# Will this change to a Trainium2 kernel pass its check?

The kernel runs 3 model parts in a row (beit, qwen317, starcoder3) on the 8 cores of one Trainium2 chip. It is written with Tile and Bass and kept as a source tree under src/, which a build step joins into one file. The check builds it, runs it in the instruction-level simulator with the race detector on, and compares the outputs with a reference. The source before the change passes.

## The change

~~~diff
--- a/src/beit/attn.py
+++ b/src/beit/attn.py
@@ -9,7 +9,7 @@
     return (s["a_pa"], (u + 1) // 4) if u % 4 == 3 else (s["a_pd"], u + 1 - (u + 1) // 4)
 def pe(k):
     nc, s, p, pT, v = k.nc.tensor, k.sem, k.sb("b_p"), k.sb("b_pT"), k.sb("b_v")
-    clock.spin(k, 3, 6)
+    clock.spin(k, 3, 3)
     nc.wait_ge(s["l_z"], 2)
     nc.wait_ge(s["l_qe"], 3 * TILES)
     nc.wait_ge(s["l_ve"], TILES)
--- a/src/beit/ln1.py
+++ b/src/beit/ln1.py
@@ -1,13 +1,13 @@
 from src.beit import fold, load
 from src.beit.config import FT, TILES
-from src.common import clock, consts, stream
+from src.common import clock, stream
 from src.common.counts import ROOT_LN1, STAT_LN1
 from src.common.kit import ACT, ADD, MUL, SUB
 SEMS = ("l_z", "l_st", "l_hn", "l_tr", "l_ev", "l_qk", "l_v", "l_qe", "l_ve")
 def dve(k):
     nc, s = k.nc.vector, k.sem
     x, bn, mv = k.sb("b_x"), k.sb("b_bn"), k.sb("b_mv")
-    for i in range(TILES + 4):
+    for i in range(TILES + 3):
         if i < TILES:
             stream.landed(k, nc, load.X[i])
             for c in range(2):
@@ -19,15 +19,12 @@
             normalize(k, 0)
         if 2 <= i <= TILES:
             normalize(k, i - 1)
+        if i == 2:
+            fold.bias_dve(k)
         if i == 3:
-            fold.bias_dve(k)
-        if i == 4:
             fold.value_dve(k)
-        if i == TILES + 3:
-            consts.vecs_dve(k, 1)
-            consts.vecs_dve(k, 2)
-        if i >= 4:
-            n = i - 4
+        if i >= 3:
+            n = i - 3
             nc.wait_ge(s["l_v"], n + 1)
             if n == 0:
                 nc.wait_ge(s["w_d"], 5)
@@ -48,12 +45,12 @@
         if i < TILES:
             nc.wait_ge(s["stat"], STAT_LN1 + i + 1)
             nc.activation(k.sb("b_rs")[:, i : i + 1], k.sb("b_mv")[:, i, 1:2], ACT.Sqrt, bias=k.sb("eps6")[:]).then_inc(s["root"], 1)
+        if i != 1 and i <= TILES:
+            n = max(i - 1, 0)
+            nc.wait_ge(s["l_tr"], n + 1)
+            nc.activation(hT[:, :, n * 128 : (n + 1) * 128], k.bank_bf(n % 2).rearrange("p (j t) -> p j t", j=FT), ACT.Copy).then_inc(s["l_ev"], 1)
         if i == 0:
             fold.scale_act(k)
-        if 2 <= i <= TILES + 1:
-            n = i - 2
-            nc.wait_ge(s["l_tr"], n + 1)
-            nc.activation(hT[:, :, n * 128 : (n + 1) * 128], k.bank_bf(n % 2).rearrange("p (j t) -> p j t", j=FT), ACT.Copy).then_inc(s["l_ev"], 1)
         if i >= 3:
             n = i - 3
             ps, at = k.bank(4 + n % 2), slice(n * 128, (n + 1) * 128)
@@ -77,13 +74,8 @@
         if i == 0:
             fold.bias_pe(k)
             clock.spin(k, 2, 4)
-        if i == 3:
+        if i == 2:
             fold.value_pe(k)
-        if i == TILES:
-            nc.wait_ge(s["w_d"], 5)
-            consts.pe(k, 1)
-            consts.pe(k, 2)
-            clock.spin(k, 3, 4)
         if i >= 1:
             n = i - 1
             if n == 0:
--- a/src/beit/load.py
+++ b/src/beit/load.py
@@ -2,15 +2,20 @@
 from src.beit.config import ORDER, SLOT, TILES
 from src.common.consts import VECS, column
 from src.common.kit import ADD, MUL
-WQKV, BV, SMALL, TOEP, WO, WUP, WDOWN, END = 1, 8, 9, 16, 17, 19, 20, 21
-X = (0, 4, 5, 6, 7)
+WQKV, BV, TOEP, WO, WUP, SMALL, WDOWN, END = 2, 8, 9, 10, 12, 13, 20, 21
+X = (0, 1, 5, 6, 7)
 SEMS = ("b_pre", "b_ga")
 def first_loads(k):
     x, wq = k.ins["beit_x"], k.sb("b_wqkv")
     tiles = [(k.sb("b_x")[:, i, :], x[i * 128 : (i + 1) * 128, :], None) for i in range(TILES)]
     weights = [(wq[:, n, :, :], by_eight(k.ins[f"beit_w_{name}"][:, :]), None) for n, name in enumerate(("q", "k", "v"))]
-    out = tiles[:1] + weights + tiles[1:]
+    out = tiles[:2] + weights + tiles[2:]
     out.append((k.sb("b_bv")[:], k.ins["beit_b_v"][:].partition_broadcast(128), None))
+    bias = k.ins["beit_pos_bias"]
+    out.append((k.sb("b_toep")[:], bass.AP(bias[:, :].tensor, 0, [[1, 128], [1279, 2], [1, 1152]]), None))
+    wo = rows(k, "beit_w_o")
+    out += [(k.sb("b_wo")[:, j : j + 4, :], wo[:, j : j + 4, :], None) for j in (0, 4)]
+    out.append((k.sb("b_wup")[:], rows(k, "beit_w_up"), None))
     assert len(out) == SMALL
     return out
 def loads(k, pid):
@@ -19,11 +24,6 @@
     for i in ORDER:
         a = SLOT[i]
         out.append((k.sb("b_xown")[a * 16 : (a + 1) * 16, :], x[bass.ds(pid * 16 + i * 128, 16), :], None))
-    bias = k.ins["beit_pos_bias"]
-    out.append((k.sb("b_toep")[:], bass.AP(bias[:, :].tensor, 0, [[1, 128], [1279, 2], [1, 1152]]), None))
-    wo = rows(k, "beit_w_o")
-    out += [(k.sb("b_wo")[:, j : j + 4, :], wo[:, j : j + 4, :], None) for j in (0, 4)]
-    out.append((k.sb("b_wup")[:], rows(k, "beit_w_up"), None))
     out.append((k.sb("b_wdown")[:], rows(k, "beit_w_down"), (("l_qe", 3 * TILES), ("l_ve", TILES))))
     assert len(out) == END - SMALL
     return out
--- a/src/common/counts.py
+++ b/src/common/counts.py
@@ -1,4 +1,4 @@
-SEMS = ("root", "flip", "stat", "sent", "first_sent", "end1", "end2", "end3", "end4", "end5")
+SEMS = ("root", "flip", "stat", "sent", "first_sent", "end2", "end3", "end4", "end5")
 ROOT_LN1, ROOT_LN2, ROOT_QIN, ROOT_QK, ROOT_QMLP, ROOT_STAR = 0, 5, 6, 8, 10, 12
 STAT_LN1, STAT_LN2, STAT_QMLP, STAT_STAR = 0, 5, 6, 8
 
--- a/src/main.py
+++ b/src/main.py
@@ -48,21 +48,20 @@
         k.y0_all = nc.dram_tensor("y0_all", [640, 1024], BF)
         k.y1_all = nc.dram_tensor("y1_all", [256, 2048], BF)
         k.sem = sems.take(tc, LOCAL, REMOTE)
-        used = [n for n in plan.tensors if n not in (*second.FIRST_USED, *third.FIRST_USED, *fourth.FIRST_USED)]
-        end1, end2, end3, end4, end5 = (k.sem[f"end{n}"] for n in (1, 2, 3, 4, 5))
-        with tc.tile_critical(name="attention", done={(end1, 1): k.memory(used)}):
+        used = [n for n in plan.tensors if n not in (*third.FIRST_USED, *fourth.FIRST_USED)]
+        end2, end3, end4, end5 = (k.sem[f"end{n}"] for n in (2, 3, 4, 5))
+        with tc.tile_critical(name="layers", done={(end2, 1): k.memory(used), (end2, 2): [k.y0_all[:, :], k.y1_all[:, :]]}):
             first.sp(k)
+            second.sp(k)
             first.pe(k)
+            second.pe(k)
             first.act(k)
+            second.act(k)
             first.dve(k)
+            second.dve(k)
             first.pool(k)
+            second.pool(k)
         rank = nc.partition_id([mybir.EngineType.SP, mybir.EngineType.Activation])
-        with tc.tile_critical(name="hidden", done={(end2, 1): k.memory(second.USED), (end2, 2): [k.y0_all[:, :], k.y1_all[:, :]]}):
-            second.sp(k)
-            second.pe(k)
-            second.act(k)
-            second.dve(k)
-            second.pool(k)
         with tc.If(rank == 0):
             nc.sync.dma_start(out=outs[0][:, :], in_=k.y0_all[:, :], max_dma_last_dim=1024)
             nc.sync.dma_start(out=outs[1][:, :], in_=k.y1_all[:, :], max_dma_last_dim=1024)
--- a/src/qwen/load.py
+++ b/src/qwen/load.py
@@ -1,23 +1,23 @@
 from src.beit.load import END as BEIT_END, rows
 from src.common.kit import MUL
 WQ = BEIT_END
-WGU = WQ + 1
+WKV = WQ + 1
+WGU = WKV + 2
 WO = WGU + 4
-WKV = WO + 1
-WGU2 = WKV + 2
+WGU2 = WO + 1
 WDOWN = WGU2 + 2
 END = WDOWN + 6
 GATE_UP = (WGU, WGU + 1, WGU + 2, WGU + 3, WGU2, WGU2 + 1)
-SEMS = ("q_small_in",)
+SEMS = ("q_small_in", "q_gain")
 def loads(k):
     mixed, normed, handed, joined = (("a_in", 80),), (("h_in1", 16),), (("y_in1", 16), ("ss_in1", 16)), (("h2_in0", 16),)
     def projection(name, lo, n, credits):
         return k.sb("q_wqkv")[:, :, lo : lo + n], rows(k, f"qwen317_w_{name}"), credits
     def gate_up(c, n, credits):
         return k.sb("q_wgu")[:, c, :, n * 256 : (n + 1) * 256], rows(k, f"qwen317_w_{('gate', 'up')[n]}")[:, :, c * 256 : (c + 1) * 256], credits
-    out = [projection("q", 0, 256, None), gate_up(0, 0, None), gate_up(0, 1, None), gate_up(1, 0, mixed), gate_up(1, 1, mixed),
-           (k.sb("q_wo")[:], rows(k, "qwen317_w_o"), normed), projection("k", 256, 128, normed), projection("v", 384, 128, normed),
-           gate_up(2, 0, handed), gate_up(2, 1, handed)]
+    out = [projection("q", 0, 256, None), projection("k", 256, 128, None), projection("v", 384, 128, None), gate_up(0, 0, None),
+           gate_up(0, 1, mixed), gate_up(1, 0, mixed), gate_up(1, 1, mixed), (k.sb("q_wo")[:], rows(k, "qwen317_w_o"), mixed),
+           gate_up(2, 0, normed), gate_up(2, 1, normed)]
     down = rows(k, "qwen317_w_down")
     out += [(k.sb("q_wdown")[:, m, :], down[:, m, :], handed if m < 3 else joined) for m in range(6)]
     assert len(out) == END - WQ
@@ -27,11 +27,17 @@
     for n, name in enumerate(("cos", "sin")):
         k.nc.sync.dma_start(out=k.sb("q_cs")[:, :, n, :], in_=k.ins[f"qwen317_{name}"][:, :].rearrange("(a p) c -> p a c", p=128)).then_inc(s, 16)
     for n, name in enumerate(("qn", "kn")):
-        k.nc.sync.dma_start(out=k.sb("q_gn")[:, n, :], in_=k.ins[f"qwen317_g_{name}"][:].partition_broadcast(128)).then_inc(s, 16)
+        k.nc.sync.dma_start(out=k.sb("q_gnrow")[0:1, n * 128 : (n + 1) * 128], in_=k.ins[f"qwen317_g_{name}"][:].unsqueeze(0)).then_inc(s, 16)
+def gains_pe(k):
+    k.nc.tensor.wait_ge(k.sem["q_small_in"], 64)
+    k.nc.tensor.matmul(k.bank(6)[:, 0:256], k.sb("ones")[0:1, :], k.sb("q_gnrow")[0:1, :], start=True, stop=True).then_inc(k.sem["q_gain"], 1)
+def gains_dve(k):
+    k.nc.vector.wait_ge(k.sem["q_gain"], 1)
+    k.nc.vector.tensor_copy(k.sb("q_gn")[:].rearrange("p n c -> p (n c)"), k.bank(6)[:, 0:256]).then_inc(k.sem["q_gain"], 1)
 def tables_pool(k):
     nc, cs, gn, tab = k.nc.gpsimd, k.sb("q_cs"), k.sb("q_gn"), k.sb("q_tab")
     nc.wait_ge(k.sem["o_d"], 13)
-    nc.wait_ge(k.sem["q_small_in"], 64)
+    nc.wait_ge(k.sem["q_gain"], 2)
     for t in range(4):
         half = slice(0, 64) if t in (0, 3) else slice(64, 128)
         for n, heads in enumerate((slice(0, 2), slice(2, 3))):
--- a/src/qwen/plan.py
+++ b/src/qwen/plan.py
@@ -13,6 +13,7 @@
     assert end <= ACTS + 40_960
     attn3, end = stack(ACTS + 45_568, ("b_hg", (128, 2, 256), BF), ("q_mixT", (128, 2, 2, 128), BF))
     attn4, end = stack(ACTS + 49_152, ("q_tab", (128, 2, 4, 3, 64), F32))
+    gains, _ = stack(ACTS + 56_064, ("q_gnrow", (1, 256), BF))
     recv, end = stack(W1 + 35_328, ("q_recv_o", (128, 2, 2048), BF))
     assert end == W2
     recv2, _ = stack(W2, ("q_recv", (128, 2, 2048), BF))
@@ -25,5 +26,5 @@
                       *mlp.ROWS, ("r_sq", (128, 2, 256), F32), ("r_g", (128, 2, 384), F32), ("r_tok", (128, 2, 64), F32), ("r_rs", (128, 2, 16), F32),
                       ("s_mom", (128, 2, 48), F32), ("s_h", (128, 2, 384), BF))
     assert end <= ACTS + 58_880, end - ACTS
-    return weights + early + attn + attn2 + attn3 + attn4 + recv + recv2 + wide + turned + inputs + tok + part + acts
+    return weights + early + attn + attn2 + attn3 + attn4 + gains + recv + recv2 + wide + turned + inputs + tok + part + acts
 
--- a/src/sections/first.py
+++ b/src/sections/first.py
@@ -17,6 +17,9 @@
     clock.spin(k, 2, 3)
     b_ln1.pe(k)
     b_attn.pe(k)
+    consts.pe(k, 1)
+    consts.pe(k, 2)
+    q_load.gains_pe(k)
     b_oproj.pe(k)
     b_mlp.up_pe(k)
     for a in range(5):
@@ -77,9 +80,12 @@
     consts.dve(k)
     b_ln1.zeros_dve(k)
     b_ln1.dve(k)
+    b_attn.dve(k)
+    consts.vecs_dve(k, 1)
+    consts.vecs_dve(k, 2)
     consts.dve_late(k)
     b_load.small_dve(k)
-    b_attn.dve(k)
+    q_load.gains_dve(k)
     b_oproj.dve(k)
     for a in range(5):
         b_mlp.down_dve(k, a)
@@ -111,8 +117,8 @@
 def pool(k):
     consts.pool(k)
     b_fold.scale_pool(k)
+    b_attn.pool(k)
     b_oproj.residual_pool(k)
-    b_attn.pool(k)
     b_oproj.pool(k)
     q_load.tables_pool(k)
     for a in range(5):
@@ -130,10 +136,7 @@
     stream.issue(k, b_load.first_loads(k), 0)
     consts.loads(k, k.nc.sync, 1)
     consts.loads(k, k.nc.sync, 2)
+    q_load.small_sp(k)
     stream.issue(k, b_load.loads(k, k.nc.sync.partition_id()), b_load.SMALL)
-    q_load.small_sp(k)
     stream.issue(k, q_load.loads(k), b_load.END, b_load.END)
-    for name, count in (("x_o", 8), ("t_a", 9), ("x_d", 3), ("x_ed", 4), ("x_ea", 4), ("h2_in0", 16)):
-        k.nc.sync.wait_ge(k.sem[name], count)
-    k.nc.sync.nop().then_inc(k.sem["end1"], 1)
 
--- a/src/sections/second.py
+++ b/src/sections/second.py
@@ -6,9 +6,6 @@
 from src.star import mlp as s_mlp
 from src.star import norm as s_norm
 Q, S = q_mlp.M, s_mlp.M
-FIRST_USED = ("q_hx0", "q_hx1", "m_tok", "s_hx0", "s_hx1", "s_bup", "q_recv", "q_y1T", "q_y1", "m_hid", "m_silu", "s_mom", "s_t", "s_h", "s_h_all", "s_wup", "s_wdown", "s_bd", "s_res", "s_part", "s_recv", "s_xa", "s_xb", "s_xr")
-USED = (*FIRST_USED, "b_y0", "ident", "pick", "ones", "ones32", "twos32", "eps5", "eps6", "warm", "vecs2", "b_y0T", "q_recv_o", "q_h2T", "q_h2_all", "q_wgu", "q_wdown", "q_part", "q_x1T",
-        "r_sq", "r_g", "r_tok", "r_rs")
 def pe(k):
     q_mlp.up_pe(k, 0, lambda: q_oproj.sum_pe(k, 1))
     q_oproj.square_pe(k, 1)
~~~

## Review

Which banks do consts.pe and vecs_dve use, and what do they wait for?

~~~text
$ cat -n src/common/consts.py | sed -n '1,80p'
1	from concourse import mybir
2	from src.common.kit import ADD, BF, F32, FREE
3	PACKS = (
4	    (("beit_b_q", 1), ("beit_b_k", 1)),
5	    (("beit_g_m", 8), ("beit_b_m", 8), ("beit_b_up", 4), ("beit_b_down", 8), ("beit_ls_m", 8)),
6	    (("qwen317_g_a", 16), ("qwen317_g_m", 16), ("starcoder3_g_m", 24), ("starcoder3_b_m", 24), ("starcoder3_b_up", 6)),
7	)
8	WIDTH = tuple(sum(n for _, n in pack) for pack in PACKS)
9	SEMS = ("c_pool", "c_d", "c_v0", "c_v1", "c_v2", "c_p")
10	VECS = (7, 8, 9)
11	PLACE = ((3, 600), (2, 0), (2, 64))
12	MASKED = -1e30
13	def rows():
14	    return [("ident", (128, 128), BF), ("flip", (128, 128), BF), ("pick", (128, 16), BF), ("spread", (128, 240), BF), ("ident32", (128, 128), F32), ("ones", (128, 128), BF),
15	            *((f"vecs{p}", (128, w), F32) for p, w in enumerate(WIDTH)),
16	            ("mask", (128, 128), BF), ("warm", (128, 8), F32), ("ones32", (128, 1), F32), ("twos32", (128, 1), F32), ("eps6", (128, 1), F32), ("eps5", (128, 1), F32)]
17	def column(k, name, j, n=1):
18	    for p, pack in enumerate(PACKS):
19	        at = 0
20	        for other, count in pack:
21	            if other == name:
22	                return k.sb(f"vecs{p}")[:, at + j : at + j + n]
23	            at += count
24	    raise KeyError(name)
25	def loads(k, engine, p):
26	    at = 0
27	    for name, n in PACKS[p]:
28	        src = k.ins[name][:].rearrange("(j f) -> j f", f=128)
29	        engine.dma_start(out=k.sb(f"vec_rows{p}")[at : at + n, :], in_=src).then_inc(k.sem[f"c_v{p}"], 16)
30	        at += n
31	def pool(k):
32	    nc, s = k.nc.gpsimd, k.sem["c_pool"]
33	    for name in ("ident", "flip", "mask"):
34	        nc.memset(k.sb(name)[:], 0.0).then_inc(s, 1)
35	    differ, least = mybir.AluOpType.not_equal, mybir.AluOpType.is_ge
36	    for n, (name, step, base, op, fill) in enumerate((("ident", -1, 0, differ, 1.0), ("flip", 1, -127, differ, 1.0), ("mask", -1, 0, least, MASKED))):
37	        t = k.sb(name)[:]
38	        nc.wait_ge(s, n + 1)
39	        nc.affine_select(out=t, in_=t, pattern=[[step, 128]], compare_op=op, fill=fill, base=base, channel_multiplier=1).then_inc(s, 1)
40	def dve(k):
41	    nc, s = k.nc.vector, k.sem
42	    for name, value in (("eps6", 1e-6), ("eps5", 1e-5), ("ones", 1.0), ("ones32", 1.0), ("twos32", 2.0), ("spread", 0.0)):
43	        nc.memset(k.sb(name)[:], value).then_inc(s["c_d"], 1)
44	def turned(k, p):
45	    return k.bank_bf(PLACE[p][0])[:, PLACE[p][1] : PLACE[p][1] + WIDTH[p]]
46	def vecs_dve(k, p):
47	    k.nc.vector.wait_ge(k.sem["c_p"], 3 if p else 1)
48	    k.nc.vector.tensor_copy(k.sb(f"vecs{p}")[:], turned(k, p)).then_inc(k.sem["c_d"], 1)
49	def dve_late(k):
50	    nc, s, ident = k.nc.vector, k.sem, k.sb("ident")
51	    nc.wait_ge(s["c_pool"], 4)
52	    nc.tensor_copy(k.sb("ident32")[:], ident[:]).then_inc(s["c_d"], 1)
53	    with k.nc.allow_low_precision("sums of zeros and one 1 are exact"):
54	        nc.tensor_reduce(k.sb("pick")[:], ident[:].rearrange("p (r q) -> p q r", q=16), axis=FREE, op=ADD).then_inc(s["c_d"], 1)
55	    nc.wait_ge(s["c_d"], 11)
56	    nc.tensor_copy(k.sb("spread")[:, 112:128], k.sb("pick")[:]).then_inc(s["c_d"], 1)
57	def pe(k, p):
58	    nc, s, n = k.nc.tensor, k.sem, WIDTH[p]
59	    nc.wait_ge(s["c_pool"], 4)
60	    nc.wait_ge(s[f"c_v{p}"], 16 * len(PACKS[p]))
61	    nc.transpose(turned(k, p), k.sb(f"vec_rows{p}")[0:n, :], k.sb("ident")[0:n, 0:n]).then_inc(s["c_p"], 1)
~~~

What order do the tensor and scalar engines run the sections in before the change, in src/sections/first.py?

~~~text
$ cat -n src/sections/first.py | sed -n '1,80p'
1	from src.beit import attn as b_attn
2	from src.beit import fold as b_fold
3	from src.beit import ln1 as b_ln1
4	from src.beit import load as b_load
5	from src.beit import mlp as b_mlp
6	from src.beit import oproj as b_oproj
7	from src.beit import tail as b_tail
8	from src.common import clock, consts, stream
9	from src.qwen import attn as q_attn
10	from src.qwen import load as q_load
11	from src.qwen import oproj as q_oproj
12	from src.qwen import qkv as q_qkv
13	def pe(k):
14	    k.nc.tensor.wait_ge(k.sem["c_pool"], 4)
15	    clock.spin(k, 3, 6)
16	    consts.pe(k, 0)
17	    clock.spin(k, 2, 3)
18	    b_ln1.pe(k)
19	    b_attn.pe(k)
20	    b_oproj.pe(k)
21	    b_mlp.up_pe(k)
22	    for a in range(5):
23	        b_mlp.down_pe(k, a)
24	        if a in (2, 3):
25	            b_tail.reduce_pe(k, a - 2)
26	        if a in (3, 4):
27	            b_tail.square_pe(k, a - 3)
28	    q_qkv.pe(k, 0, 0, 16)
29	    for a in (2, 3, 4):
30	        b_tail.reduce_pe(k, a)
31	    q_qkv.pe(k, 1, 0, 8)
32	    q_attn.turn_pe(k, 0)
33	    q_qkv.pe(k, 1, 8, 12)
34	    q_attn.scores_pe(k, 0)
35	    q_qkv.pe(k, 1, 12, 16)
36	    q_attn.weights_pe(k, 0)
37	    q_attn.mix_pe(k, 0)
38	    q_oproj.pe(k, 0, 0, 2)
39	    q_attn.turn_pe(k, 1)
40	    q_oproj.pe(k, 0, 2, 4)
41	    q_attn.scores_pe(k, 1)
42	    q_attn.weights_pe(k, 1)
43	    q_attn.mix_pe(k, 1)
44	    q_oproj.sum_pe(k, 0)
45	    q_oproj.pe(k, 1, 0, 2)
46	    q_oproj.square_pe(k, 0)
47	    q_oproj.pe(k, 1, 2, 4)
48	    for a in range(5):
49	        b_tail.rows_pe(k, a)
50	def act(k):
51	    b_load.gains(k, k.nc.scalar)
52	    consts.loads(k, k.nc.scalar, 0)
53	    b_ln1.act(k)
54	    b_attn.act(k)
55	    b_oproj.act(k)
56	    b_mlp.up_act(k)
57	    for a in range(5):
58	        b_mlp.down_act(k, a)
59	        if a in (2, 3):
60	            b_tail.square_act(k, a - 2)
61	        if a in (3, 4):
62	            b_tail.square_out(k, a - 3)
63	    k.warm("Sqrt", 5)
64	    q_qkv.root_act(k, 0)
65	    q_qkv.root_act(k, 1)
66	    q_qkv.empty_act(k, 0)
67	    q_attn.soft_act(k, 0)
68	    q_qkv.empty_act(k, 1)
69	    q_oproj.empty_act(k, 0)
70	    q_attn.soft_act(k, 1)
71	    k.warm("Sqrt", 2)
72	    q_oproj.rows_act(k, 0)
73	    q_oproj.empty_act(k, 1)
74	    for a in range(5):
75	        b_tail.rows_act(k, a)
76	def dve(k):
77	    consts.dve(k)
78	    b_ln1.zeros_dve(k)
79	    b_ln1.dve(k)
80	    consts.dve_late(k)
~~~

The remaining part of src/sections/first.py holds the vector, pool and sync streams. Which calls stand ahead of and behind the moved consts.vecs_dve, b_attn.pool, small_sp and the removed end1 waits?

~~~text
$ cat -n src/sections/first.py | sed -n '80,145p'
80	    consts.dve_late(k)
81	    b_load.small_dve(k)
82	    b_attn.dve(k)
83	    b_oproj.dve(k)
84	    for a in range(5):
85	        b_mlp.down_dve(k, a)
86	        if a in (2, 3):
87	            b_tail.reduce_dve(k, a - 2)
88	            b_tail.gain_dve(k, a - 2)
89	    q_qkv.order_dve(k, 0)
90	    q_qkv.order_dve(k, 1)
91	    q_qkv.root_dve(k, 0)
92	    q_qkv.root_dve(k, 1)
93	    q_qkv.rotate_dve(k, 0)
94	    q_attn.turn_dve(k, 0)
95	    q_attn.soft_dve(k, 0)
96	    for a in (2, 3, 4):
97	        b_tail.reduce_dve(k, a)
98	    q_attn.norm_dve(k, 0)
99	    q_attn.weights_dve(k, 0)
100	    q_attn.mix_dve(k, 0)
101	    q_qkv.rotate_dve(k, 1)
102	    q_oproj.empty_dve(k, 0)
103	    q_attn.turn_dve(k, 1)
104	    q_attn.soft_dve(k, 1)
105	    q_attn.norm_dve(k, 1)
106	    q_attn.weights_dve(k, 1)
107	    q_attn.mix_dve(k, 1)
108	    q_oproj.rows_dve(k, 0)
109	    q_oproj.norm_dve(k, 0)
110	    q_oproj.empty_dve(k, 1)
111	def pool(k):
112	    consts.pool(k)
113	    b_fold.scale_pool(k)
114	    b_oproj.residual_pool(k)
115	    b_attn.pool(k)
116	    b_oproj.pool(k)
117	    q_load.tables_pool(k)
118	    for a in range(5):
119	        b_mlp.down_pool(k, a)
120	        if a in (2, 3):
121	            b_tail.early_pool(k, a - 2)
122	        if a in (3, 4):
123	            b_tail.square_pool(k, a - 3)
124	    q_qkv.value_pool(k, 0)
125	    q_qkv.value_pool(k, 1)
126	    q_oproj.empty_pool(k, 0)
127	    q_oproj.norm_pool(k, 0)
128	    q_oproj.empty_pool(k, 1)
129	def sp(k):
130	    stream.issue(k, b_load.first_loads(k), 0)
131	    consts.loads(k, k.nc.sync, 1)
132	    consts.loads(k, k.nc.sync, 2)
133	    stream.issue(k, b_load.loads(k, k.nc.sync.partition_id()), b_load.SMALL)
134	    q_load.small_sp(k)
135	    stream.issue(k, q_load.loads(k), b_load.END, b_load.END)
136	    for name, count in (("x_o", 8), ("t_a", 9), ("x_d", 3), ("x_ed", 4), ("x_ea", 4), ("h2_in0", 16)):
137	        k.nc.sync.wait_ge(k.sem[name], count)
138	    k.nc.sync.nop().then_inc(k.sem["end1"], 1)
~~~

The functions of src/beit/attn.py come after those of ln1 on the tensor, scalar and vector engines. Which banks does attention use, and what does its vector part wait for?

~~~text
$ cat -n src/beit/attn.py | sed -n '1,80p'
1	from src.beit import load
2	from src.beit.config import ORDER, TILES
3	from src.common import clock, exchange, stream
4	from src.common.kit import ACT, FREE, MAX
5	UNITS, DEPTH = 2 * TILES, 3
6	SEMS = ("a_s", "a_max", "a_exp", "a_rec", "a_pt", "a_pd", "a_pa", "a_av", "a_mix", "a_sent")
7	REMOTE = ("a_in",)
8	def emptied(s, u):
9	    return (s["a_pa"], (u + 1) // 4) if u % 4 == 3 else (s["a_pd"], u + 1 - (u + 1) // 4)
10	def pe(k):
11	    nc, s, p, pT, v = k.nc.tensor, k.sem, k.sb("b_p"), k.sb("b_pT"), k.sb("b_v")
12	    clock.spin(k, 3, 6)
13	    nc.wait_ge(s["l_z"], 2)
14	    nc.wait_ge(s["l_qe"], 3 * TILES)
15	    nc.wait_ge(s["l_ve"], TILES)
16	    stream.landed(k, nc, load.TOEP)
17	    for u in range(DEPTH):
18	        scores(k, u)
19	    for u in range(UNITS):
20	        nc.wait_ge(s["a_exp"], u + 1)
21	        if u:
22	            nc.wait_ge(*emptied(s, u - 1))
23	        for c in range(TILES):
24	            tr = nc.transpose(k.bank_bf(6)[:, c * 128 : (c + 1) * 128], p[:, u % DEPTH, c * 128 : (c + 1) * 128], k.sb("ident")[:])
25	        tr.then_inc(s["a_pt"], 1)
26	        if u + DEPTH < UNITS:
27	            scores(k, u + DEPTH)
28	        nc.wait_ge(*emptied(s, u))
29	        if u:
30	            nc.wait_ge(s["a_mix"], u)
31	        head = u % 2 * 64
32	        for c in range(TILES):
33	            mm = nc.matmul(k.bank(7)[:, 0:64], pT[:, u % 2, c * 128 : (c + 1) * 128], v[:, c, head : head + 64], start=c == 0, stop=c == TILES - 1)
34	        mm.then_inc(s["a_av"], 1)
35	def scores(k, u):
36	    nc, i, head = k.nc.tensor, ORDER[u // 2], u % 2
37	    ps, u0 = banks(k, u), 512 - 128 * i
38	    for lo, hi in ((0, 512), (512, 640)):
39	        nc.matmul(ps[:, lo:hi], k.sb("flip")[:], k.sb("b_toep")[:, head, u0 + lo : u0 + hi], start=True, stop=False)
40	        mm = nc.matmul(ps[:, lo:hi], k.sb("b_qT")[:, head, i * 128 : (i + 1) * 128], k.sb("b_kT")[:, lo:hi], start=False, stop=True)
41	    mm.then_inc(k.sem["a_s"], 1)
42	def banks(k, u):
43	    return k.bank(2 * (u % DEPTH), 2)
44	def dve(k):
45	    nc, s = k.nc.vector, k.sem
46	    for u in range(-2, UNITS):
47	        if u + 2 < UNITS:
48	            n = u + 2
49	            nc.wait_ge(s["a_s"], n + 1)
50	            nc.tensor_reduce(k.sb("b_nmax")[:, n : n + 1], banks(k, n)[:, 0:640], axis=FREE, op=MAX, negate=True).then_inc(s["a_max"], 1)
51	        if u >= 0:
52	            nc.wait_ge(s["a_exp"], u + 1)
53	            nc.reciprocal(k.sb("b_rec")[:, u : u + 1], k.sb("b_sum")[:, u : u + 1]).then_inc(s["a_rec"], 1)
54	            if u % 4 != 3:
55	                nc.wait_ge(s["a_pt"], u + 1)
56	                if u >= 2:
57	                    nc.wait_ge(s["a_av"], u - 1)
58	                nc.tensor_copy(k.sb("b_pT")[:, u % 2, :], k.bank_bf(6)[:, 0:640]).then_inc(s["a_pd"], 1)
59	def act(k):
60	    nc, s = k.nc.scalar, k.sem
61	    for u in range(UNITS + 2):
62	        if u < UNITS:
63	            nc.wait_ge(s["a_max"], u + 1)
64	            if u >= DEPTH:
65	                nc.wait_ge(s["a_pt"], u - DEPTH + 1)
66	            nc.activation(k.sb("b_p")[:, u % DEPTH, :], banks(k, u)[:, 0:640], ACT.Exp, bias=k.sb("b_nmax")[:, u : u + 1],
67	                          accum_out=k.sb("b_sum")[:, u : u + 1]).then_inc(s["a_exp"], 1)
68	        if 1 <= u <= UNITS and u % 4 == 0:
69	            n = u - 1
70	            nc.wait_ge(s["a_pt"], n + 1)
71	            nc.wait_ge(s["a_av"], n - 1)
72	            nc.activation(k.sb("b_pT")[:, 1, :], k.bank_bf(6)[:, 0:640], ACT.Copy).then_inc(s["a_pa"], 1)
73	        if u >= 2:
74	            n = u - 2
75	            nc.wait_ge(s["a_av"], n + 1)
76	            nc.wait_ge(s["a_rec"], n + 1)
77	            nc.activation(k.sb("b_mix")[:, n // 2, n % 2 * 64 : n % 2 * 64 + 64], k.bank(7)[:, 0:64], ACT.Copy,
78	                          scale=k.sb("b_rec")[:, n : n + 1]).then_inc(s["a_mix"], 1)
79	def pool(k):
80	    for a in range(TILES):
~~~

consts.py puts the turned packs 1 and 2 in bank 2, which attention scores unit 7 uses too; the tensor engine waits a_exp 10 before the new consts.pe. May beit oproj overwrite banks 2 or 6 before vecs_dve and gains_dve have read them?

~~~text
$ cat -n src/beit/oproj.py | sed -n '1,80p'
1	from src.beit import load
2	from src.beit.config import FT, OWN, TILES
3	from src.common import clock, exchange, stream
4	from src.common.consts import column
5	from src.common.counts import ROOT_LN2, STAT_LN2
6	from src.common.kit import ACT, ADD, MUL, SUB
7	SEMS = ("o_p", "o_d", "o_a", "o_xb", "h_sent")
8	RESIDUAL = 19
9	QUARTERS, QUARTER = 4, 256
10	REMOTE = ("h_in0", "h_in1")
11	HALF = FT // 2
12	PIECE = 4
13	def pe(k):
14	    nc, s, ident, mixo, h2 = k.nc.tensor, k.sem, k.sb("ident"), k.sb("b_mixo"), k.sb("b_h2")
15	    clock.spin(k, 5, 10)
16	    nc.wait_ge(s["a_in"], exchange.LANDED * TILES)
17	    turn(nc, (k.bank_bf(0), k.bank_bf(1)), mixo, ident, s["o_p"])
18	    nc.wait_ge(s["o_d"], 1)
19	    nc.wait_ge(s["o_a"], 1)
20	    for n in range(QUARTERS):
21	        for j in range(FT):
22	            if n == 0 and j % HALF == 0:
23	                stream.landed(k, nc, load.WO + j // HALF)
24	            mm = nc.matmul(quarter(k, n), k.sb("b_mixT")[:, j, :], k.sb("b_wo")[:, j, n * QUARTER : (n + 1) * QUARTER], start=j == 0, stop=j == FT - 1)
25	        mm.then_inc(s["o_p"], 1)
26	    turn(nc, (k.bank_bf(4), k.bank_bf(5)), h2, ident, s["o_p"], ((s["o_d"], 15), (s["o_a"], 2)))
27	    nc.wait_ge(s["o_d"], 12)
28	    for j in range(FT):
29	        t = nc.transpose(k.bank(6 + j // HALF)[:, j % HALF * OWN : (j % HALF + 1) * OWN], k.sb("b_x1")[:, j * 128 : (j + 1) * 128], k.sb("ident32")[0:OWN, 0:OWN])
30	        if j % HALF == HALF - 1:
31	            t.then_inc(s["o_p"], 1)
32	def quarter(k, n):
33	    return k.bank(n)[0:OWN, 0:QUARTER]
34	def residual_pool(k):
35	    nc, s, xb = k.nc.gpsimd, k.sem["o_xb"], k.sb("b_xb")
36	    nc.wait_ge(k.sem["l_ve"], TILES)
37	    for n in range(7):
38	        stream.landed(k, nc, load.SMALL + n)
39	    nc.tensor_tensor(xb[:], k.sb("b_bo")[:], k.sb("b_lsa")[:], MUL).then_inc(s, 1)
40	    nc.wait_ge(s, 1)
41	    nc.tensor_tensor(xb[:], xb[:], k.sb("b_xown")[:], ADD).then_inc(s, 1)
42	def turn(nc, banks, src, ident, done, ready=None):
43	    for j in range(FT):
44	        if ready and j % HALF == 0:
45	            nc.wait_ge(*ready[j // HALF])
46	        t = nc.transpose(banks[j // HALF][:, j % HALF * OWN : (j % HALF + 1) * OWN], src[:, j * 128 : (j + 1) * 128], ident[0:OWN, 0:OWN])
47	        if j % HALF == HALF - 1:
48	            t.then_inc(done, 1)
49	def dve(k):
50	    nc, s, x1, xb = k.nc.vector, k.sem, k.sb("b_x1"), k.sb("b_xb")
51	    bn, mv, rs = k.sb("b_bn")[0:OWN], k.sb("b_mv")[0:OWN], k.sb("b_rs")[0:OWN]
52	    nc.wait_ge(s["o_p"], 1)
53	    nc.tensor_copy(k.sb("b_mixT")[:, 0:HALF, :], k.bank_bf(0)[:, 0 : HALF * OWN].rearrange("p (j t) -> p j t", t=OWN)).then_inc(s["o_d"], 1)
54	    nc.wait_ge(s["o_xb"], 2)
55	    for n in range(QUARTERS):
56	        at = slice(n * QUARTER, (n + 1) * QUARTER)
57	        nc.wait_ge(s["o_p"], 3 + n)
58	        nc.tensor_tensor(x1[:, at], quarter(k, n), k.sb("b_lsa")[:, at], MUL).then_inc(s["o_d"], 1)
59	        nc.wait_ge(s["o_d"], 3 * n + 2)
60	        nc.tensor_tensor(x1[:, at], x1[:, at], xb[:, at], ADD).then_inc(s["o_d"], 1)
61	        nc.wait_ge(s["o_d"], 3 * n + 3)
62	        nc.bn_stats(out=bn[:, n // 2, n % 2, :], in_=x1[:, at]).then_inc(s["o_d"], 1)
63	    nc.wait_ge(s["o_d"], 13)
64	    nc.bn_aggr(out=mv[:, 0, :], in_=bn[:, 0:2, :, :].rearrange("p a b c -> p (a b) c")).then_inc(s["stat"], 1)
65	    nc.wait_ge(s["root"], ROOT_LN2 + 1)
66	    nc.reciprocal(rs[:, 0:1], rs[:, 0:1]).then_inc(s["flip"], 1)
67	    nc.wait_ge(s["flip"], ROOT_LN2 + 1)
68	    nc.scalar_tensor_tensor(rs[:, 1:2], mv[:, 0, 0:1], -1.0, rs[:, 0:1], MUL, MUL).then_inc(s["o_d"], 1)
69	    nc.tensor_scalar(k.sb("b_h2")[:, 0:512], x1[:, 0:512], mv[:, 0, 0:1], rs[:, 0:1], SUB, MUL).then_inc(s["o_d"], 1)
70	    nc.wait_ge(s["o_p"], 7)
71	    for j in range(HALF):
72	        nc.tensor_scalar(k.sb("b_h2T")[:, j, :], k.bank_bf(4)[:, j * OWN : (j + 1) * OWN], column(k, "beit_g_m", j), column(k, "beit_b_m", j), MUL, ADD).then_inc(s["o_d"], 1)
73	    for h in range(2):
74	        nc.wait_ge(s["o_p"], 9 + h)
75	        src = k.bank(6 + h)[:, 0 : HALF * OWN].rearrange("p (j a q) -> p a j q", j=HALF, q=16)
76	        out = k.sb("b_xbT")[:, :, h * HALF : (h + 1) * HALF, :]
77	        for a in range(TILES):
78	            bias = k.sb("b_bdl")[:, h * HALF : (h + 1) * HALF].unsqueeze(2).to_broadcast([128, HALF, 16])
79	            nc.tensor_tensor(out[:, a, :, :], src[:, a, :, :], bias, ADD).then_inc(s["o_d"], 1)
80	def act(k):
~~~

Oproj writes bank 2 only after o_d 1, which follows vecs_dve and gains_dve on the vector engine, so banks 2 and 6 hold there. What does src/sections/second.py do on the tensor and scalar engines now that end1 no longer stands before it?

~~~text
$ cat -n src/sections/second.py | sed -n '1,80p'
1	from src.beit import tail as b_tail
2	from src.common import exchange, mlp, stream
3	from src.qwen import mlp as q_mlp
4	from src.qwen import oproj as q_oproj
5	from src.star import load as s_load
6	from src.star import mlp as s_mlp
7	from src.star import norm as s_norm
8	Q, S = q_mlp.M, s_mlp.M
9	FIRST_USED = ("q_hx0", "q_hx1", "m_tok", "s_hx0", "s_hx1", "s_bup", "q_recv", "q_y1T", "q_y1", "m_hid", "m_silu", "s_mom", "s_t", "s_h", "s_h_all", "s_wup", "s_wdown", "s_bd", "s_res", "s_part", "s_recv", "s_xa", "s_xb", "s_xr")
10	USED = (*FIRST_USED, "b_y0", "ident", "pick", "ones", "ones32", "twos32", "eps5", "eps6", "warm", "vecs2", "b_y0T", "q_recv_o", "q_h2T", "q_h2_all", "q_wgu", "q_wdown", "q_part", "q_x1T",
11	        "r_sq", "r_g", "r_tok", "r_rs")
12	def pe(k):
13	    q_mlp.up_pe(k, 0, lambda: q_oproj.sum_pe(k, 1))
14	    q_oproj.square_pe(k, 1)
15	    q_mlp.up_pe(k, 1)
16	    mlp.turn_pe(k, Q, 0)
17	    q_mlp.up_pe(k, 2)
18	    mlp.turn_pe(k, Q, 1)
19	    mlp.down_pe(k, Q, 0, lambda: mlp.turn_pe(k, Q, 2))
20	    q_mlp.up_pe(k, 3)
21	    q_mlp.up_pe(k, 4)
22	    mlp.turn_pe(k, Q, 3)
23	    s_norm.sum_pe(k, 0)
24	    q_mlp.up_pe(k, 5, lambda: s_norm.total_pe(k, 0))
25	    mlp.turn_pe(k, Q, 4)
26	    mlp.down_pe(k, Q, 1, lambda: mlp.turn_pe(k, Q, 5))
27	    s_mlp.up_pe(k, 0)
28	    s_mlp.up_pe(k, 1)
29	    s_norm.rows_pe(k, 0)
30	    mlp.turn_pe(k, S, 0)
31	    s_mlp.up_pe(k, 2, lambda: s_norm.sum_pe(k, 1))
32	    mlp.turn_pe(k, S, 1)
33	    s_norm.total_pe(k, 1)
34	    mlp.down_pe(k, S, 0, lambda: mlp.turn_pe(k, S, 2))
35	    s_norm.rows_pe(k, 1)
36	def act(k):
37	    q_oproj.rows_act(k, 1)
38	    k.warm("Silu", 3)
39	    for u in (0, 1, 2):
40	        q_mlp.up_act(k, u)
41	    mlp.down_act(k, Q, 0)
42	    q_mlp.up_act(k, 3)
43	    q_mlp.up_act(k, 4)
44	    s_norm.out_act(k, 0)
45	    s_norm.root_act(k, 0)
46	    k.warm("Silu", 6)
47	    q_mlp.up_act(k, 5)
48	    mlp.down_act(k, Q, 1)
49	    s_norm.rows_act(k, 0)
50	    k.warm("Gelu_apprx_tanh", 4)
51	    for u in (0, 1):
52	        s_mlp.up_act(k, u)
53	    s_norm.out_act(k, 1)
54	    s_mlp.up_act(k, 2)
55	    s_norm.root_act(k, 1)
56	    k.warm("Gelu_apprx_tanh", 5)
57	    mlp.down_act(k, S, 0)
58	    s_norm.rows_act(k, 1)
59	def dve(k):
60	    mlp.order_dve(k, Q, 0)
61	    q_oproj.rows_dve(k, 1)
62	    q_oproj.norm_dve(k, 1)
63	    q_mlp.up_dve(k, 0)
64	    q_mlp.up_dve(k, 1)
65	    mlp.turn_dve(k, Q, 0)
66	    q_mlp.up_dve(k, 2)
67	    mlp.turn_dve(k, Q, 1)
68	    mlp.turn_dve(k, Q, 2)
69	    mlp.down_dve(k, Q, 0)
70	    mlp.order_dve(k, Q, 1)
71	    q_mlp.up_dve(k, 3)
72	    q_mlp.up_dve(k, 4)
73	    mlp.turn_dve(k, Q, 3)
74	    s_norm.out_dve(k, 0)
75	    s_norm.moments_dve(k, 0)
76	    s_norm.norm_dve(k, 0)
77	    q_mlp.up_dve(k, 5)
78	    mlp.turn_dve(k, Q, 4)
79	    mlp.turn_dve(k, Q, 5)
80	    mlp.down_dve(k, Q, 1)
~~~

The end1 wait covered x_o, x_d, x_ea, x_ed, t_a and h2_in0. Where does src/qwen/oproj.py increment the x semaphores, and which tensors and banks do sum_pe, square_pe and the rows functions touch?

~~~text
$ cat -n src/qwen/oproj.py | sed -n '1,80p'
1	from src.common import exchange, rows, stream
2	from src.common.consts import column
3	from src.common.counts import ROOT_QMLP, STAT_QMLP
4	from src.common.kit import ACT, ADD, FREE, MUL
5	from src.qwen import load
6	from src.qwen.config import D, FT
7	SEMS = ("x_o", "x_ed", "x_ea", "x_p", "x_d", "x_sq")
8	REMOTE = ("o_in0", "o_in1", "h2_in0", "h2_in1")
9	def pe(k, a, c0=0, c1=4):
10	    nc, s = k.nc.tensor, k.sem
11	    if a == 0 and c0 == 0:
12	        stream.landed(k, nc, load.WO)
13	    nc.wait_ge(s["q_me"], a + 1)
14	    if a:
15	        nc.wait_ge(s["x_ed"], 2)
16	        nc.wait_ge(s["x_ea"], 2)
17	    for c in range(c0, c1):
18	        if a == 0 and c < 2:
19	            nc.wait_ge(s["q_pe"], 1)
20	        for g in range(2):
21	            mm = nc.matmul(k.bank(4 + c), k.sb("q_mixT")[:, a, g, :], k.sb("q_wo")[:, g, c * 512 : (c + 1) * 512], start=g == 0, stop=g == 1)
22	        mm.then_inc(s["x_o"], 1)
23	def empty_dve(k, a):
24	    for c in (0, 2):
25	        k.nc.vector.wait_ge(k.sem["x_o"], 4 * a + c + 1)
26	        k.nc.vector.tensor_copy(k.sb("q_part")[:, a, c * 512 : (c + 1) * 512], k.bank(4 + c)).then_inc(k.sem["x_ed"], 1)
27	def empty_act(k, a):
28	    for c in (1, 3):
29	        k.nc.scalar.wait_ge(k.sem["x_o"], 4 * a + c + 1)
30	        k.nc.scalar.activation(k.sb("q_part")[:, a, c * 512 : (c + 1) * 512], k.bank(4 + c), ACT.Copy).then_inc(k.sem["x_ea"], 1)
31	def empty_pool(k, a):
32	    nc, s = k.nc.gpsimd, k.sem
33	    nc.wait_ge(s["x_ed"], 2 * a + 2)
34	    nc.wait_ge(s["x_ea"], 2 * a + 2)
35	    exchange.scatter(k, k.sb("q_recv_o")[:, a, :], k.sb("q_part")[:, a, :], "R (S q) c -> S (R q) c", f"o_in{a}", "p_sent")
36	def sum_pe(k, a):
37	    nc, s = k.nc.tensor, k.sem
38	    nc.wait_ge(s[f"o_in{a}"], exchange.LANDED)
39	    if a == 0:
40	        nc.wait_ge(s["q_ex"], 4)
41	    else:
42	        nc.wait_ge(s["root"], ROOT_QMLP + 1)
43	    rows.add_up(k, k.bank(3), k.sb("q_recv_o")[:, a, :], FT).then_inc(s["x_p"], 1)
44	def square_pe(k, a):
45	    nc, s = k.nc.tensor, k.sem
46	    nc.wait_ge(s["stat"], STAT_QMLP + a + 1)
47	    nc.matmul(k.bank(3)[:, 256:272], k.sb("ones32")[:].to_broadcast([128, 128]), k.sb("r_tok")[:, a, 0:16], start=True, stop=True).then_inc(s["x_p"], 1)
48	def rows_dve(k, a):
49	    nc, s, x1 = k.nc.vector, k.sem, k.sb("q_x1T")[:, a, :]
50	    nc.wait_ge(s["x_p"], 2 * a + 1)
51	    y0 = k.sb("b_y0T")[:, a, :].unsqueeze(1).to_broadcast([128, 2, 128])
52	    nc.tensor_tensor(x1.rearrange("p (n c) -> p n c", n=2), k.bank(3)[:, 0:256].rearrange("p (n c) -> p n c", n=2), y0, ADD).then_inc(s["x_d"], 1)
53	    nc.wait_ge(s["x_d"], 3 * a + 1)
54	    gain = rows.each_token(column(k, "qwen317_g_m", 0, FT), FT)
55	    nc.tensor_tensor(rows.tiles(k.sb("r_g")[:, a, 0:256]), rows.tiles(x1), gain, MUL).then_inc(s["x_d"], 1)
56	    nc.wait_ge(s["x_sq"], a + 1)
57	    nc.tensor_reduce(k.sb("r_tok")[:, a, 0:16], rows.by_token(k.sb("r_sq")[:, a, :]), axis=FREE, op=ADD).then_inc(s["stat"], 1)
58	def rows_act(k, a):
59	    nc, s = k.nc.scalar, k.sem
60	    nc.wait_ge(s["x_d"], 3 * a + 1)
61	    nc.activation(k.sb("r_sq")[:, a, :], k.sb("q_x1T")[:, a, :], ACT.Square).then_inc(s["x_sq"], 1)
62	    nc.wait_ge(s["x_p"], 2 * a + 2)
63	    nc.activation(k.sb("r_rs")[:, a, :], k.bank(3)[:, 256:272], ACT.Sqrt, bias=k.sb("eps6")[:], scale=1.0 / D).then_inc(s["root"], 1)
64	def norm_dve(k, a):
65	    nc, s, rs = k.nc.vector, k.sem, k.sb("r_rs")[:, a, :]
66	    nc.wait_ge(s["root"], ROOT_QMLP + a + 1)
67	    nc.reciprocal(rs, rs).then_inc(s["flip"], 1)
68	    nc.wait_ge(s["flip"], ROOT_QMLP + a + 1)
69	    nc.tensor_tensor(rows.tiles(k.sb("q_h2T")[:, a, :]), rows.tiles(k.sb("r_g")[:, a, 0:256]), rows.each_tile(rs, FT), MUL).then_inc(s["x_d"], 1)
70	def norm_pool(k, a):
71	    k.nc.gpsimd.wait_ge(k.sem["x_d"], 3 * a + 3)
72	    exchange.spread(k, k.sb("q_h2_all")[:, a, :, :], k.sb("q_h2T")[:, a, :], "R p c -> S p R c", f"h2_in{a}", "sent")
~~~

t_a 9 was in the removed wait. Which tail functions increment t_a and t_d, and which tensors do rows_pe and rows_act touch late in the first section?

~~~text
$ cat -n src/beit/tail.py | sed -n '1,80p'
1	from src.beit.config import EARLY, FT, ORDER, TILES
2	from src.common import exchange, rows
3	from src.common.consts import column
4	from src.common.kit import ACT, ADD, MUL
5	SEMS = ("t_p", "t_d", "t_a", "t_g", "y_sent")
6	SUM = (1, 2, 5, 6, 7)
7	REMOTE = ("y_in0", "y_in1", "ss_in0", "ss_in1", "y0_in")
8	LAND = (16, 16, 16, 32, 48)
9	def reduce_pe(k, a):
10	    nc, s = k.nc.tensor, k.sem
11	    nc.wait_ge(s[f"d_in{min(a, EARLY)}"], LAND[a] if a < EARLY else LAND[TILES - 1])
12	    if a == 2:
13	        nc.wait_ge(s["d_ed"], 4)
14	        nc.wait_ge(s["d_ea"], 4)
15	    if a == 4:
16	        nc.wait_ge(s["t_a"], 4)
17	    for j in range(FT):
18	        mm = nc.matmul(bank(k, a)[:, j * 16 : (j + 1) * 16], k.sb("b_recv")[:, a, j * 128 : (j + 1) * 128], k.sb("pick")[:, 0:16], start=True, stop=True)
19	    mm.then_inc(s["t_p"], 1)
20	def bank(k, a):
21	    return k.bank((0, 1, 6, 7, 5)[a])
22	def reduce_dve(k, a):
23	    nc, s, tmp = k.nc.vector, k.sem, k.sb("b_ytmp")[:, a % 2, :, :]
24	    nc.wait_ge(s["t_p"], SUM[a])
25	    if a >= 2:
26	        nc.wait_ge(s["t_d"], 2 * a - 2)
27	    scale = k.sb("b_lsmT")[:].unsqueeze(2).to_broadcast([128, FT, 16])
28	    nc.tensor_tensor(tmp, bank(k, a)[:, 0:128].rearrange("p (j q) -> p j q", q=16), scale, MUL).then_inc(s["t_d"], 1)
29	    nc.wait_ge(s["t_d"], 2 * a + 1)
30	    nc.tensor_tensor(k.sb("b_y0T")[:, a, :], tmp.rearrange("p j q -> p (j q)"), k.sb("b_xbT")[:, a, :, :].rearrange("p j q -> p (j q)"), ADD).then_inc(s["t_d"], 1)
31	def square_act(k, a):
32	    nc, s = k.nc.scalar, k.sem
33	    nc.wait_ge(s["t_d"], 2 * a + 2)
34	    nc.activation(k.sb("b_ysq")[:, a, :], k.sb("b_y0T")[:, a, :], ACT.Square).then_inc(s["t_a"], 1)
35	def square_pe(k, a):
36	    nc, s = k.nc.tensor, k.sem
37	    nc.wait_ge(s["t_a"], a + 1)
38	    nc.wait_ge(s["d_ea" if a else "d_ed"], 3)
39	    for j in range(FT):
40	        mm = nc.matmul(k.bank(4 + a)[0:16, 0:1], k.sb("b_ysq")[:, a, j * 16 : (j + 1) * 16], k.sb("ones")[:, 0:1], start=j == 0, stop=j == FT - 1)
41	    mm.then_inc(s["t_p"], 1)
42	def square_out(k, a):
43	    nc, s = k.nc.scalar, k.sem
44	    nc.wait_ge(s["t_p"], a + 3)
45	    nc.activation(k.sb("q_ss")[:, a : a + 1], k.bank(4 + a)[0:16, 0:1], ACT.Copy).then_inc(s["t_a"], 1)
46	def gain_dve(k, a):
47	    nc, s = k.nc.vector, k.sem
48	    nc.wait_ge(s["t_d"], 2 * a + 2)
49	    out = k.sb("b_hg")[:, a, :].rearrange("p (n c) -> p n c", n=2)
50	    for n in range(2):
51	        op = nc.tensor_tensor(rows.tiles(out[:, n, :]), rows.tiles(k.sb("b_y0T")[:, a, :]), rows.each_token(column(k, "qwen317_g_a", 8 * n, 8), 8), MUL)
52	    op.then_inc(s["t_g"], 1)
53	def early_pool(k, a):
54	    k.nc.gpsimd.wait_ge(k.sem["t_g"], a + 1)
55	    exchange.spread(k, k.sb("q_h_all")[:, a, :, :], k.sb("b_hg")[:, a, :], "R p t -> S p R t", f"y_in{a}", "y_sent")
56	def square_pool(k, a):
57	    k.nc.gpsimd.wait_ge(k.sem["t_a"], a + 3)
58	    exchange.spread(k, k.sb("q_ss_all")[:, a : a + 1], k.sb("q_ss")[:, a : a + 1], "R q c -> S (R q) c", f"ss_in{a}", "y_sent")
59	def rows_pe(k, a):
60	    nc, s = k.nc.tensor, k.sem
61	    nc.wait_ge(s["t_d"], 2 * a + 2)
62	    nc.wait_ge(s["q_un"], 2)
63	    if a >= 2:
64	        nc.wait_ge(s["t_a"], a + 3)
65	    nc.transpose(k.bank_bf(a % 2)[:, 0:128], k.sb("b_y0T")[:, a, :], k.sb("ident")[:]).then_inc(s["t_p"], 1)
66	def rows_act(k, a):
67	    nc, s = k.nc.scalar, k.sem
68	    nc.wait_ge(s["t_p"], a + 8)
69	    nc.activation(k.sb("b_y0")[:, a, :], k.bank_bf(a % 2)[:, 0:128], ACT.Copy).then_inc(s["t_a"], 1)
70	def rows_pool(k):
71	    def place(a):
72	        tile = k.y0_all[ORDER[a] * 128 : ORDER[a] * 128 + 128, :]
73	        return lambda rank: tile[16 * rank : 16 * rank + 16, :].rearrange("q (j f) -> j q f", j=FT)
74	    k.nc.gpsimd.wait_ge(k.sem["t_a"], 9)
75	    exchange.to_first(k, [(place(a), k.sb("b_y0")[:, a, :]) for a in range(TILES)], "y0_in")
~~~

rows_pe(3) and rows_pe(4) use banks 1 and 0, emptied on the scalar engine with t_a 8 and 9, and of the waits printed so far the removed one on sync and that of rows_pool on the gpsimd engine (line 74) ask for t_a 9, none on the tensor engine. Does the up product of src/qwen/mlp.py wait for these itself?

~~~text
$ cat -n src/qwen/mlp.py | sed -n '1,70p'
1	from src.common import stream
2	from src.common.kit import ACT, MUL
3	from src.common.mlp import CHUNK, CHUNKS, ordered
4	from src.qwen import load
5	from src.qwen.config import FT
6	class M:
7	    arrived, gathered, input, tiles, order = "h2_in", "q_h2_all", "q_hx", FT, 0
8	    down, down_load, part, recv = "q_wdown", load.WDOWN, "q_part", "q_recv"
9	    unit, half, first, chunks, sent = 0, 0, 0, 4, 32
10	def up_pe(k, u, halfway=None):
11	    nc, s, a, c = k.nc.tensor, k.sem, u // CHUNKS, u % CHUNKS
12	    if a == 0:
13	        stream.landed(k, nc, load.GATE_UP[2 * c])
14	        stream.landed(k, nc, load.GATE_UP[2 * c + 1])
15	    if u >= 2:
16	        nc.wait_ge(s["m_h"], u - 1)
17	    for j in range(FT):
18	        ordered(k, M, a, j)
19	        if halfway and j == FT // 2:
20	            halfway()
21	        mm = nc.matmul(k.bank(u % 2), k.sb(f"q_hx{a}")[:, j, :], k.sb("q_wgu")[:, c, j, :], start=j == 0, stop=j == FT - 1)
22	    mm.then_inc(s["m_u"], 1)
23	def up_act(k, u):
24	    nc, s = k.nc.scalar, k.sem
25	    nc.wait_ge(s["m_u"], u + 1)
26	    if u >= 2:
27	        nc.wait_ge(s["m_h"], u - 1)
28	    nc.activation(k.sb("m_silu")[:, u % 2, :], k.bank(u % 2)[:, 0:CHUNK], ACT.Silu).then_inc(s["m_s"], 1)
29	def up_dve(k, u):
30	    nc, s = k.nc.vector, k.sem
31	    nc.wait_ge(s["m_s"], u + 1)
32	    if u >= 2:
33	        nc.wait_ge(s["m_t"], u - 1)
34	    nc.tensor_tensor(k.sb("m_tok")[:, u % 2, :], k.bank(u % 2)[:, CHUNK : 2 * CHUNK], k.sb("m_silu")[:, u % 2, :], MUL).then_inc(s["m_h"], 1)
~~~

The shared MLP code supplies order_dve, turn_pe, down_pe and the memory rows in ROWS. Which banks and tensors does it use, and which waits protect them from the first section?

~~~text
$ cat -n src/common/mlp.py | sed -n '1,80p'
1	from src.common import exchange, stream
2	from src.common.kit import ACT, BF
3	CHUNKS, CHUNK = 3, 256
4	SEMS = ("m_o", "m_u", "m_s", "m_h", "m_t", "m_e", "m_d", "m_ed", "m_ea", "p_sent")
5	REMOTE = ("p_in0", "p_in1", "p_in2", "p_in3", "p_last")
6	ROWS = [("m_hid", (128, 2, 6, 128), BF), ("m_silu", (128, 2, CHUNK), BF)]
7	FIRST_BANK = 2
8	def order_dve(k, M, a):
9	    nc, s = k.nc.vector, k.sem
10	    nc.wait_ge(s[f"{M.arrived}{a}"], exchange.LANDED)
11	    if M.half and a:
12	        nc.wait_ge(s["p_sent"], M.sent)
13	    for g in range(M.tiles // 4):
14	        out = k.sb(f"{M.input}{a}")[:, 4 * g : 4 * g + 4, :].rearrange("p j (r q) -> p r j q", q=16)
15	        src = k.sb(M.gathered)[:, a, :, 64 * g : 64 * g + 64].rearrange("p r (j q) -> p r j q", q=16)
16	        nc.tensor_copy(out, src).then_inc(s["m_o"], 1)
17	def ordered(k, M, a, j):
18	    if j % 4 == 0:
19	        k.nc.tensor.wait_ge(k.sem["m_o"], M.order + M.tiles // 4 * a + j // 4 + 1)
20	def turn_pe(k, M, u):
21	    nc, s, n, a = k.nc.tensor, k.sem, M.unit + u, u // CHUNKS
22	    nc.wait_ge(s["m_h"], n + 1)
23	    nc.wait_ge(s["m_e"], n)
24	    if u % CHUNKS == 0:
25	        nc.wait_ge(s["m_ed"], (M.first + M.chunks * a) // 2)
26	    for m in range(2):
27	        t = nc.transpose(k.bank_bf(4)[:, m * 128 : (m + 1) * 128], k.sb("m_tok")[:, n % 2, m * 128 : (m + 1) * 128], k.sb("ident")[:])
28	    t.then_inc(s["m_t"], 1)
29	def turn_dve(k, M, u):
30	    nc, s, n, a, c = k.nc.vector, k.sem, M.unit + u, u // CHUNKS, u % CHUNKS
31	    nc.wait_ge(s["m_t"], n + 1)
32	    if c == 0 and M.half:
33	        nc.wait_ge(s["m_d"], M.before * (a + 1))
34	    nc.tensor_copy(k.sb("m_hid")[:, a, 2 * c : 2 * c + 2, :], k.bank_bf(4)[:, 0:CHUNK].rearrange("p (m t) -> p m t", m=2)).then_inc(s["m_e"], 1)
35	def down_pe(k, M, a, last_turn):
36	    nc, s = k.nc.tensor, k.sem
37	    for c in range(M.chunks):
38	        n = M.first + M.chunks * a + c
39	        if c >= 4:
40	            nc.wait_ge(s["m_ea" if c % 2 else "m_ed"], (n - 4) // 2 + 1)
41	        elif c == 0 and n:
42	            nc.wait_ge(s["m_ed"], n // 2)
43	            nc.wait_ge(s["m_ea"], n // 2)
44	        for m in range(6):
45	            if c == 0 and a == 0:
46	                stream.landed(k, nc, M.down_load + m)
47	            if c == 0 and m == 0:
48	                nc.wait_ge(s["m_e"], M.unit + CHUNKS * a + 2)
49	            if c == 0 and m == 4:
50	                last_turn()
51	                nc.wait_ge(s["m_e"], M.unit + CHUNKS * (a + 1))
52	            bank = FIRST_BANK if c == 0 else 4 + c % 4
53	            mm = nc.matmul(k.bank(bank), k.sb("m_hid")[:, a, m, :], k.sb(M.down)[:, m, c * 512 : (c + 1) * 512], start=m == 0, stop=m == 5)
54	        mm.then_inc(s["m_d"], 1)
55	def down_dve(k, M, a):
56	    empty(k, k.nc.vector, M, a, 0)
57	def down_act(k, M, a):
58	    empty(k, k.nc.scalar, M, a, 1)
59	def empty(k, engine, M, a, odd):
60	    s = k.sem
61	    if M.sent:
62	        engine.wait_ge(s["p_sent"], M.sent)
63	    for c in range(odd, M.chunks, 2):
64	        engine.wait_ge(s["m_d"], M.first + M.chunks * a + c + 1)
65	        out, ps = k.sb(M.part)[:, a, c * 512 : (c + 1) * 512], k.bank(4 + c % 4 if c else FIRST_BANK)
66	        if odd:
67	            engine.activation(out, ps, ACT.Copy).then_inc(s["m_ea"], 1)
68	        else:
69	            engine.tensor_copy(out, ps).then_inc(s["m_ed"], 1)
70	def down_pool_in_two(k, M, a):
71	    nc, s, n, half = k.nc.gpsimd, k.sem, M.first + M.chunks * a, M.chunks // 2
72	    for lo, hi, landed in ((0, half, f"p_in{M.half + a}"), (half, M.chunks, "p_last")):
73	        nc.wait_ge(s["m_ed"], n // 2 + (hi + 1) // 2)
74	        nc.wait_ge(s["m_ea"], n // 2 + hi // 2)
75	        at = slice(lo * 512, hi * 512)
76	        exchange.scatter(k, k.sb(M.recv)[:, a, at], k.sb(M.part)[:, a, at], "R (S q) c -> S (R q) c", landed, "p_sent")
77	def down_pool(k, M, a):
78	    nc, s, n = k.nc.gpsimd, k.sem, M.first + M.chunks * (a + 1)
79	    nc.wait_ge(s["m_ed"], n // 2)
80	    nc.wait_ge(s["m_ea"], n // 2)
~~~

up_pe waits landed loads and m_o, and for u of 2 or more m_h; none of these waits t_a 8 or 9, so bank 0 after rows_pe(4) stays open. Does a grep over the whole of src/ show any other waiter of t_a that could order up_pe(0) behind rows_act(4)?

~~~text
$ grep -rnE '"t_a"|"m_o"|"h2_in|"u_m"' src
src/qwen/mlp.py:7:    arrived, gathered, input, tiles, order = "h2_in", "q_h2_all", "q_hx", FT, 0
src/qwen/load.py:13:    mixed, normed, handed, joined = (("a_in", 80),), (("h_in1", 16),), (("y_in1", 16), ("ss_in1", 16)), (("h2_in0", 16),)
src/qwen/oproj.py:8:REMOTE = ("o_in0", "o_in1", "h2_in0", "h2_in1")
src/qwen/oproj.py:72:    exchange.spread(k, k.sb("q_h2_all")[:, a, :, :], k.sb("q_h2T")[:, a, :], "R p c -> S p R c", f"h2_in{a}", "sent")
src/sections/first.py:136:    for name, count in (("x_o", 8), ("t_a", 9), ("x_d", 3), ("x_ed", 4), ("x_ea", 4), ("h2_in0", 16)):
src/common/mlp.py:4:SEMS = ("m_o", "m_u", "m_s", "m_h", "m_t", "m_e", "m_d", "m_ed", "m_ea", "p_sent")
src/common/mlp.py:16:        nc.tensor_copy(out, src).then_inc(s["m_o"], 1)
src/common/mlp.py:19:        k.nc.tensor.wait_ge(k.sem["m_o"], M.order + M.tiles // 4 * a + j // 4 + 1)
src/beit/tail.py:5:SEMS = ("t_p", "t_d", "t_a", "t_g", "y_sent")
src/beit/tail.py:16:        nc.wait_ge(s["t_a"], 4)
src/beit/tail.py:34:    nc.activation(k.sb("b_ysq")[:, a, :], k.sb("b_y0T")[:, a, :], ACT.Square).then_inc(s["t_a"], 1)
src/beit/tail.py:37:    nc.wait_ge(s["t_a"], a + 1)
src/beit/tail.py:45:    nc.activation(k.sb("q_ss")[:, a : a + 1], k.bank(4 + a)[0:16, 0:1], ACT.Copy).then_inc(s["t_a"], 1)
src/beit/tail.py:57:    k.nc.gpsimd.wait_ge(k.sem["t_a"], a + 3)
src/beit/tail.py:64:        nc.wait_ge(s["t_a"], a + 3)
src/beit/tail.py:69:    nc.activation(k.sb("b_y0")[:, a, :], k.bank_bf(a % 2)[:, 0:128], ACT.Copy).then_inc(s["t_a"], 1)
src/beit/tail.py:74:    k.nc.gpsimd.wait_ge(k.sem["t_a"], 9)
src/beit/mlp.py:7:SEMS = ("u_m", "u_g", "d_o", "d_ed", "d_ea", "d_sent")
src/beit/mlp.py:26:                mm.then_inc(s["u_m"], 1)
src/beit/mlp.py:30:        nc.wait_ge(s["u_m"], m + 1)
src/star/load.py:15:        out.append((k.sb("s_wup")[:, 0:LAST, at], up[:, 0:LAST, at], (("u_m", 4), ("h2_in0", 16))))
src/star/load.py:17:    out.append((k.sb("s_bup")[0:1, :], k.ins["starcoder3_b_up"][:].unsqueeze(0), (("m_o", 8),)))
~~~

Apart from end1, the waiters of t_a are calls of src/beit/tail.py, and q_mlp.up_pe has none.

## Verdict

1. The change advances ln1, moves the pack turns past attention, reorders loads and merges the first two sections without end1.
2. Turns: b_attn.pe waits a_exp 10 and emptied before banks 2 and 6 are reused. Oproj writes bank 2 after o_d 1, behind the vector copies.
3. Section seam, the weightiest: tail.rows_pe(4) writes bank 0 and rows_act(4) (tail.py 66-69) reads it on the scalar engine, raising t_a to 9. The tensor engine itself last waits t_a 7. Formerly sync waited t_a 9 before end1.
4. Now q_mlp.up_pe(0) follows directly and writes bank 0 (qwen/mlp.py 21). It waits its loads and m_o. m_o needs h2_in0, which needs q_oproj.rows_act(0), placed before tail.rows_act in first.py 72-75; m_h is waited from u = 2 only. The matmul of up_pe(0) and the scalar read are unordered: a race. Bank 1 is covered: square_pe(1), ahead of up_pe(1), waits for the stat of q_oproj.rows_dve(1), which needs q_oproj.rows_act(1), behind the tail rows on the scalar engine.
5. Open: the full exchange code and the other readers of packs 1 and 2 were not opened.

Forecast: data race.

## The check

~~~text
tile_stack_beit_qwen317_starcoder3.py: 37 modules, 1739 lines
E   concourse.bass_interp.WorkerRaceCondition: Worker process crashed during simulation: 1 (exit code 1), 3 (exit code 1), 4 (exit code 1), 5 (exit code 1), 7 (exit code 1), 8 (exit code 1)
E   Worker 1 raised bass_rust.PsumBankConflict: PSUM bank conflict (core 0): PE WRITE(psum_all) and the earlier Activation READ(psum_all) both use PSUM bank 0, partitions 0-31, and nothing orders them: the earlier instruction is Activation instruction #110 and engine PE is only synchronized with Activation instructions through #108. Two engines may not access one 2048-byte PSUM bank within the same 32-partition quadrant at the same time, reads included and whether or not their bytes overlap (here partitions 0-127 on Activation and 0-127 on PE): the bank is one single-ported RAM per partition and the hardware does not arbitrate. On trn2 the NEFF runs to completion and NRT reports TRAINIUM_NC_ERROR_TYPE_PSUM_COLLISION (NRT_EXEC_COMPLETED_WITH_ERR, code 1004), a colliding read can return corrupted data and a colliding Activation or DVE write is mostly dropped; measured for every pairing of a PE write, an Activation read or write and a DVE read or write in one block, clean across quadrants and across banks. Order the two with a semaphore wait, or put them on different banks. (neuron-cc's
E   Prior Instruction I-2153 : ACT Activation wait:S[t_p]>=12 out=[dt.bfloat16@timed_kernel/b_y0_161_set+512:[[640, 128], [1, 128]]] in=[dt.bfloat16@psum_all_set:[[8192, 128], [1, 128]], 0, 1, 0] func=ActivationFunctionType.Copy  update:S[t_a]++1 layer=timed_kernel
E   Current Instruction I-1487 :  PE Matmult wait:S[m_o]>=1 out=[dt.float32@psum_all_set:[[4096, 128], [1, 512]]] in=[dt.bfloat16@timed_kernel/q_wgu_164_set:[[24576, 128], [1, 512]], dt.bfloat16@timed_kernel/q_hx0_189_set:[[2048, 128], [1, 128]]] start_tensor_calc=True stop_tensor_calc=False tile_size=(128, 128) tile_position=(0, 0)  layer=timed_kernel
E   Prior READ AP: PhysicalAccessPattern(ap=[[8192, 128], [1, 128]], offset=0, dtype=dt.bfloat16, dynamic_ap_info=None, memref='psum_all', memsetref='psum_all_set', shape_register=None, bass_ap=None)
E   Current WRITE AP: PhysicalAccessPattern(ap=[[4096, 128], [1, 512]], offset=0, dtype=dt.float32, dynamic_ap_info=None, memref='psum_all', memsetref='psum_all_set', shape_register=None, bass_ap=None)
E   Prior Instruction Traceback:
E     File "test_sim_stack_beit_qwen317_starcoder3.py", line 1161, in test_tile_stack_beit_qwen317_starcoder3
E       _rtest()
E     File "test_sim_stack_beit_qwen317_starcoder3.py", line 867, in test_tile_stack_beit_qwen317_starcoder3
E       _ret = tile_stack_beit_qwen317_starcoder3_kernel(tc, ins, outs)
E     File "src/main.py:58, in tile_stack_beit_qwen317_starcoder3_kernel
E       sections_first__act(k)
E     File "src/sections/first.py:78, in sections_first__act
E       beit_tail__rows_act(k, a)
E     File "src/beit/tail.py:69, in beit_tail__rows_act
E       nc.activation(k.sb("b_y0")[:, a, :], k.bank_bf(a % 2)[:, 0:128], common_kit__ACT.Copy).then_inc(s["t_a"], 1)
E   Current Instruction Traceback:
E     File "test_sim_stack_beit_qwen317_starcoder3.py", line 1161, in test_tile_stack_beit_qwen317_starcoder3
E       _rtest()
E     File "test_sim_stack_beit_qwen317_starcoder3.py", line 867, in test_tile_stack_beit_qwen317_starcoder3
E       _ret = tile_stack_beit_qwen317_starcoder3_kernel(tc, ins, outs)
E     File "src/main.py:57, in tile_stack_beit_qwen317_starcoder3_kernel
E       sections_second__pe(k)
E     File "src/sections/second.py:10, in sections_second__pe
E       qwen_mlp__up_pe(k, 0, lambda: qwen_oproj__sum_pe(k, 1))
E     File "src/qwen/mlp.py:21, in qwen_mlp__up_pe
E       mm = nc.matmul(k.bank(u % 2), k.sb(f"q_hx{a}")[:, j, :], k.sb("q_wgu")[:, c, j, :], start=j == 0, stop=j == qwen_config__FT - 1)
E   (The other workers' errors are in this exception's `raised`, and on stderr.)
1 failed
~~~

## Finding the cause

The run reports a collision on PSUM bank 0 between tail.rows_act and q_mlp.up_pe(0), as traced. The wait belongs ahead of the first product of the Qwen up projection. Does the check pass once the tensor engine itself waits t_a 9 there, before it reuses banks 0 and 1?

The message names a PSUM bank 0 conflict: the scalar read at src/beit/tail.py line 69 and the matmul at src/qwen/mlp.py line 21, which had waited m_o 1. The scalar instruction waits t_p 12, which is a + 8 with a = 4, so it is rows_act(4), the one that raises t_a to 9. The tensor engine has itself waited only t_a 7 in rows_pe(4), and m_o depends on q_oproj.rows_act(0), which precedes the tail rows on the scalar engine. Before the change the sync engine waited t_a 9 and then raised end1, which completed the first block. Removing those lines of first.py and merging the blocks in main.py left bank 0 unguarded; bank 1 is still covered by the stat wait of square_pe(1) ahead of up_pe(1).

~~~diff
--- a/src/qwen/mlp.py
+++ b/src/qwen/mlp.py
@@ -12,6 +12,8 @@
     if a == 0:
         stream.landed(k, nc, load.GATE_UP[2 * c])
         stream.landed(k, nc, load.GATE_UP[2 * c + 1])
+    if u == 0:
+        nc.wait_ge(s["t_a"], 9)
     if u >= 2:
         nc.wait_ge(s["m_h"], u - 1)
     for j in range(FT):
~~~

The check likely passes. The wait cannot block, since rows_pe(4) already stands ahead on the tensor engine, and t_a 9 covers the reads of banks 0 and 1 as well as the scalar copies of empty_act(1) before them. A further place that relied on end1 is the remaining risk.

~~~text
tile_stack_beit_qwen317_starcoder3.py: 37 modules, 1741 lines
Relative error of output 0 in the simulator: 3.366e-03
Relative error of output 1 in the simulator: 4.791e-03
Relative error of output 2 in the simulator: 5.373e-03
1 passed
~~~

## Why

In the first section, tail.rows_act(4) (src/beit/tail.py line 69) copies PSUM bank 0 into b_y0 on the scalar engine and raises t_a to 9. With the blocks merged and end1 removed, q_mlp.up_pe(0) followed rows_pe(4) on the tensor engine, whose last own wait on t_a was for 7. Its matmul (src/qwen/mlp.py line 21) waits m_o, which does not cover that read. The run stopped with a PsumBankConflict between these two instructions. Adding a wait for t_a 9 in up_pe at u == 0, and nothing else, made the check pass.

In these versions, the handover of bank 0 from rows_act(4) to up_pe(0) failed with no wait for t_a 9 in between, and held with one, by sync before end1 or by the tensor engine.

Read before the verdict: src/common/consts.py:1-80, src/sections/first.py:1-80, src/sections/first.py:80-145, src/beit/attn.py:1-80, src/beit/oproj.py:1-80, src/sections/second.py:1-80, src/qwen/oproj.py:1-80, src/beit/tail.py:1-80, src/qwen/mlp.py:1-70, src/common/mlp.py:1-80.
